# Will this change to a Trainium2 kernel pass its check?

The kernel runs 3 model parts in a row (beit, qwen317, starcoder3) on the 8 cores of one Trainium2 chip. It is written with Tile and Bass and kept as a source tree under src/, which a build step joins into one file. The check builds it, runs it in the instruction-level simulator with the race detector on, and compares the outputs with a reference. The source before the change passes.

## The change

~~~diff
--- a/src/beit/config.py
+++ b/src/beit/config.py
@@ -4,6 +4,6 @@
 EPS = 1e-6
 SCALE = 0.125
 ORDER = (3, 4, 0, 1, 2)
-UNITS = ((3, 1), (4, 1), (0, 3))
-UNIT_OF = (0, 1, 2, 2, 2)
+UNITS = ((3, 1), (4, 1), (0, 2), (2, 1))
+PLACE = ((0, 0), (1, 0), (2, 0), (2, 1), (3, 0))
 
--- a/src/beit/down.py
+++ b/src/beit/down.py
@@ -1,4 +1,4 @@
-from src.beit.config import KH, UNIT_OF
+from src.beit.config import KH, PLACE
 from src.beit.plan import W_DN
 from src.common import groups, parts, stream
 def emit(k, n, g, v, q):
@@ -11,6 +11,6 @@
     groups.tokens(k, [ps[:, 0:512], ps[:, 512:1024]], lambda kt: k["hidT"][:, n % 2, kt, :], lambda kt, h: k["b_wdn"][:, kt, h * 512 : h * 512 + 512], KH)
     sem, value = groups.free(g)
     parts.pack(k, ps, ("mm", g + 1), sem, q)
-    u, at = UNIT_OF[n], max(n - 2, 0) * 128
+    u, at = PLACE[n][0], PLACE[n][1] * 128
     parts.send(k, (sem, value + 2), q, k[f"bs{u}"][:, :, at : at + 128], f"x.s{u}")
 
--- a/src/beit/ln_in.py
+++ b/src/beit/ln_in.py
@@ -39,12 +39,9 @@
 def copy_out(k, i):
     out = k.ps[3][:].bitcast(BF)[:, (i % 2) * 1024 : (i % 2) * 1024 + 1024]
     dst = k["hc"][:, i].rearrange("p k t -> p (k t)")
-    if i % 2:
-        k.act.wait_ge(k.s["l.ev"], i)
-        after(k.act.copy(out=dst, in_=out), k.s["l.pe"], i + 1).then_inc(k.s["l.ev"], 1)
-    else:
-        k.dve.wait_ge(k.s["l.ev"], i)
-        after(k.dve.tensor_copy(out=dst, in_=out), k.s["l.pe"], i + 1).then_inc(k.s["l.ev"], 1)
+    eng, copy = (k.act, k.act.copy) if i == 3 else (k.dve, k.dve.tensor_copy)
+    eng.wait_ge(k.s["l.ev"], i)
+    after(copy(out=dst, in_=out), k.s["l.pe"], i + 1).then_inc(k.s["l.ev"], 1)
 def biases(k):
     pe = k.pe
     pe.wait_ge(k.s["c.gT"], 2)
@@ -60,8 +57,8 @@
     k.dve.wait_ge(k.s["l.fold"], 1)
     k.dve.tensor_scalar(out=k["bqs"][:], in0=k.ps[3][:, 512:513], scalar1=SCALE, scalar2=None, op0=ALU.mult)
     k.dve.tensor_copy(out=k["bcol"][:], in_=k.ps[3][:, 512:515]).then_inc(k.s["l.fold"], 1)
-def fold(k, kt, eng):
+def fold(k, kt):
     w, g = k["b_wqkv"][:, kt, :], k["gT"][:, kt : kt + 1]
-    i = k.act.activation(out=w, in_=w, func=ACTF.Copy, scale=g) if eng is k.act else k.pool.tensor_scalar(out=w, in0=w, scalar1=g, scalar2=None, op0=ALU.mult)
+    i = k.dve.tensor_scalar(out=w, in0=w, scalar1=g, scalar2=None, op0=ALU.mult) if kt < KT // 2 else k.act.activation(out=w, in_=w, func=ACTF.Copy, scale=g)
     after(i, k.s["l.fold"], 2).then_inc(k.s["l.fold"], 1)
 
--- a/src/beit/mid.py
+++ b/src/beit/mid.py
@@ -3,10 +3,10 @@
 from src.common.core import ALU
 from src.common.norms import STEPS
 from src.common.order import after
-from src.common.vectors import BLOCKS, gain
+from src.common.vectors import BEIT, gain
 def prepare(k):
     g = k.pool
-    g.wait_ge(k.s["c.vec"], 16 * BLOCKS)
+    g.wait_ge(k.s["c.vec"], 16 * BEIT)
     g.tensor_tensor(out=k["bl"][:], in0=gain(k, "beit_b_o"), in1=gain(k, "beit_ls_a"), op=ALU.mult).then_inc(k.s["o.pl"], 1)
     g.tensor_tensor(out=k["bm"][:], in0=gain(k, "beit_b_down"), in1=gain(k, "beit_ls_m"), op=ALU.mult).then_inc(k.s["o.pl"], 1)
     g.wait_ge(k.s["c.xo"], 128)
--- a/src/beit/oproj.py
+++ b/src/beit/oproj.py
@@ -1,4 +1,4 @@
-from src.beit.config import UNIT_OF
+from src.beit.config import PLACE
 from src.beit.plan import W_O
 from src.beit.scores import READ
 from src.common import parts, stream
@@ -10,6 +10,6 @@
         i = k.pe.matmul(k.ps[2][:, h * 512 : h * 512 + 512], k["mixT"][:, n % 2, :], k["b_wo"][:, h * 512 : h * 512 + 512], start=True, stop=True)
     i.then_inc(k.s["a.op"], 1)
     parts.pack(k, k.ps[2], ("a.op", n + 1), "r2", n)
-    u, at = UNIT_OF[n], max(n - 2, 0) * 128
+    u, at = PLACE[n][0], PLACE[n][1] * 128
     parts.send(k, ("r2", 2 * (READ + n + 1)), n, k[f"bs{u}"][:, :, at : at + 128], f"x.s{u}")
 
--- a/src/beit/plan.py
+++ b/src/beit/plan.py
@@ -13,12 +13,11 @@
 ]
 FFN = [("fc", (128, 2, KT, 128), BF), ("hid", (128, 2, HID), BF), ("hidT", (128, 2, KH, 128), BF)]
 SEMS = ("c.x0", "c.x1", "c.x2", "c.x3", "c.x4", "c.xo", "c.pb", "l.dv", "l.pl", "l.act", "l.pe", "l.ev", "l.fold", "q.pe", "a.sc", "a.mx", "a.av", "a.dv", "a.t1", "a.me", "a.op", "o.pl")
-FAR = tuple(f"x.s{n}" for n in range(3)) + tuple(f"x.g{n}" for n in range(3)) + ("x.y0",)
+FAR = tuple(f"x.s{n}" for n in range(4)) + tuple(f"x.g{n}" for n in range(4)) + ("x.y0",)
 def place(k):
     arena.place(k, WEIGHTS, arena.WA, arena.WB)
-    for n, (_, tiles) in enumerate(UNITS):
-        arena.place(k, [(f"fr{n}", (128, 8, tiles * 128), BF)], arena.AGX + 2 * n * arena.KIB, arena.RSX)
-        arena.place(k, [(f"bs{n}", (128, 8, tiles * 128), BF)], arena.RSX + 2 * n * arena.KIB, arena.PART)
+    for name, at, limit in (("fr", arena.AGX, arena.RSX), ("bs", arena.RSX, arena.PART)):
+        arena.place(k, [(f"{name}{n}", (128, 8, tiles * 128), BF) for n, (_, tiles) in enumerate(UNITS)], at, limit)
     arena.place(k, FIRST + ATTEND, arena.WD, arena.OWN)
     arena.place(k, FFN, arena.LIVE, arena.END)
 def loads(k):
--- a/src/beit/qkv.py
+++ b/src/beit/qkv.py
@@ -16,12 +16,11 @@
     last = TILES - 1 if not odd else TILES - 2
     sel, w = slice(odd, TILES, 2), (TILES - odd + 1) // 2
     src = lambda n: k.ps[n][:, odd * 512 : odd * 512 + w * 128].rearrange("p (i t) -> p i t", t=128)
-    for h in range(2):
-        e = slice(h * DH, h * DH + DH)
-        i = k.act.activation(out=k["qz"][e, h, sel, :], in_=src(0)[e], func=ACTF.Identity, bias=k["bqs"][e, :], scale=SCALE)
-        after(i, k.s["q.pe"], last + 1)
-    i.then_inc(k.s["r0"], 1)
+    i = k.act.activation(out=k["qz"][0:DH, 0, sel, :], in_=src(0)[0:DH], func=ACTF.Identity, bias=k["bqs"][0:DH, :], scale=SCALE)
+    after(i, k.s["q.pe"], last + 1).then_inc(k.s["r0"], 1)
+    i = k.dve.tensor_scalar(out=k["qz"][DH:128, 1, sel, :], in0=src(0)[DH:128], scalar1=SCALE, scalar2=k["bqs"][DH:128, :], op0=ALU.mult, op1=ALU.add)
+    after(i, k.s["q.pe"], last + 1).then_inc(k.s["r0"], 1)
     i = k.dve.tensor_scalar(out=k["kT"][:, sel, :], in0=src(1), scalar1=k["bcol"][:, 1:2], scalar2=None, op0=ALU.add)
-    after(i, k.s["q.pe"], last + 1).then_inc(k.s["r1"], 1)
-    after(k.act.copy(out=k["v"][:, sel, :], in_=src(2)), k.s["q.pe"], last + 1).then_inc(k.s["r2"], 1)
+    after(i, k.s["q.pe"], last + 1).then_inc(k.s["r1"], 2)
+    after(k.act.copy(out=k["v"][:, sel, :], in_=src(2)), k.s["q.pe"], last + 1).then_inc(k.s["r2"], 2)
 
--- a/src/beit/scores.py
+++ b/src/beit/scores.py
@@ -2,7 +2,7 @@
 from src.common.consts import FILLED
 from src.common.core import ACTF, ALU, AX
 from src.common.order import after
-READ = 1
+READ = 2
 def matmul(k, n, head):
     pe, ps, i = k.pe, k.ps[head], ORDER[n]
     pe.wait_ge(k.s[f"r{head}"], 2 * (READ + n))
--- a/src/beit/up.py
+++ b/src/beit/up.py
@@ -1,26 +1,27 @@
-from src.beit.config import HID, KH, KT, UNIT_OF
+from src.beit.config import HID, KH, KT, PLACE
 from src.beit.plan import W_UP
 from src.common import groups, stream, turn, unfold
 from src.common.core import ACTF
 from src.common.order import after
-def emit(k, n, g):
+def emit(k, n, g, w):
     if n >= 2:
         k.dve.wait_ge(k.s["mm"], UP_GROUP[n - 2] + 1)
-    at = max(n - 2, 0) * 128
-    unfold.emit(k, k["fc"][:, n % 2], k[f"fr{UNIT_OF[n]}"][:, :, at : at + 128], KT, f"x.g{UNIT_OF[n]}", 16)
+    (u, place), slot = PLACE[n], n % 2
+    at = place * 128
+    unfold.emit(k, k["fc"][:, slot], k[f"fr{u}"][:, :, at : at + 128], KT, f"x.g{u}", 16)
     groups.begin(k, g)
     out = groups.pair(k, g)[:, 0:HID]
     if n == 0:
         k.pe.wait_ge(k.s["c.row2"], 32)
     groups.add_row(k, out, k["row_beit_b_up"][:])
-    k.pe.wait_ge(k.s["uf"], n + 1)
+    k.pe.wait_ge(k.s["uf"], w + 1)
     before = (lambda kt: [stream.need(k, W_UP[kt // 4 * 2 + c]) for c in range(2)]) if n == 0 else None
-    groups.tokens(k, [out], lambda kt: k["fc"][:, n % 2, kt, :], lambda kt, _: k["b_wup"][:, kt, :], KT, False, before)
+    groups.tokens(k, [out], lambda kt: k["fc"][:, slot, kt, :], lambda kt, _: k["b_wup"][:, kt, :], KT, False, before)
     sem, value = groups.free(g)
     after(k.act.activation(out=k["hid"][:, n % 2, :], in_=out, func=ACTF.Gelu_apprx_tanh), k.s["mm"], g + 1).then_inc(k.s[sem], 2)
 def turn_hidden(k, n, g, v):
     sem, value = groups.free(g)
     k.pe.wait_ge(k.s[sem], value + 2)
     turn.emit(k, v, k["hidT"][:, n % 2].rearrange("p b t -> p (b t)"), k["hid"][:, n % 2, :], KH)
-UP_GROUP = (0, 1, 4, 5, 7)
+UP_GROUP = (0, 2, 4, 5, 16)
 
--- a/src/common/arena.py
+++ b/src/common/arena.py
@@ -2,7 +2,7 @@
 from src.common.core import BF, F32
 KIB = 1024
 CONST = 16512
-WA = CONST + 18 * KIB
+WA = CONST + 17 * KIB
 WB = WA + 24 * KIB
 WC = WB + 24 * KIB
 WD = WC + 12 * KIB
@@ -10,8 +10,8 @@
 AGX = OWN + 15 * KIB
 RSX = AGX + 18 * KIB
 PART = RSX + 16 * KIB
-LIVE = PART + 8 * KIB
-END = CONST + 207 * KIB
+LIVE = PART + 10 * KIB
+END = CONST + 207 * KIB + 512
 def size(shape, dtype):
     n = 4 if dtype == F32 else 2
     for d in shape[1:]:
--- a/src/common/consts.py
+++ b/src/common/consts.py
@@ -4,7 +4,7 @@
 SEMS = ("c.dve", "c.pool")
 TABLE = [
     ("ident", (128, 128), BF), ("anti", (128, 128), BF), ("mask", (128, 128), BF), ("same", (128, 16), F32), ("mean8", (128, 128), F32),
-    ("ones", (1, 512), BF), ("mhalf", (128, 4), F32), ("warm", (128, 512), BF),
+    ("ones", (1, 512), BF), ("mhalf", (128, 4), F32), ("warm", (128, 512), BF), ("tiny", (128, 8), F32),
 ]
 FILLED = 8
 def emit(k):
@@ -23,6 +23,8 @@
     after(v.tensor_reduce(out=k["same"][:], in_=ident, axis=AX.X, op=ALU.add), k.s["c.pool"], 1).then_inc(dv, 1)
     wide = k["same"][:].unsqueeze(1).to_broadcast([128, 8, 16])
     after(v.tensor_scalar(out=k["mean8"][:].rearrange("p (c t) -> p c t", t=16), in0=wide, scalar1=0.125, scalar2=None, op0=ALU.mult), dv, FILLED + 1).then_inc(dv, 1)
+def table(k, func):
+    k.act.activation(out=k["tiny"][:, 0:1], in_=k["mhalf"][:, 0:1], func=func)
 def busy(k, count, out):
     for _ in range(count):
         k.pe.matmul(out, k["warm"][:, 0:128], k["warm"][:], start=True, stop=True, skip_group_check=True)
--- a/src/common/groups.py
+++ b/src/common/groups.py
@@ -1,5 +1,5 @@
 from src.common.order import RING, after
-USED = 6
+USED = 7
 def pair(k, g):
     return k.ps[g % 3]
 def free(g):
--- a/src/common/order.py
+++ b/src/common/order.py
@@ -1,6 +1,6 @@
 GE = "sem-ge"
 RING = ("r0", "r1", "r2")
-PARTS = 4
+PARTS = 5
 SHARED = RING + ("mm", "tp", "tb", "uf", "ow.pe", "ow.dv", "ow.pl") + tuple(f"ls{n}" for n in range(PARTS)) + ("hs0", "hs1")
 def alloc(k, names):
     for n in names:
--- a/src/common/stream.py
+++ b/src/common/stream.py
@@ -2,12 +2,12 @@
 def alloc(k):
     for r in range(RING):
         k.s[f"w{r}"] = k.tc.alloc_semaphore(f"w{r}")
-def issue(k, first, loads):
+def issue(k, first, loads, depth):
     for n, (dst, src, guard) in enumerate(loads):
         load = first + n
         sem = k.s[f"w{load % RING}"]
-        if load >= RING:
-            k.sp.wait_ge(sem, 16 * (load // RING))
+        if load >= depth:
+            k.sp.wait_ge(k.s[f"w{(load - depth) % RING}"], 16 * ((load - depth) // RING + 1))
         for name, value in guard or ():
             k.sp.wait_ge(k.s[name], value)
         k.sp.dma_start(out=dst, in_=src).then_inc(sem, 16)
--- a/src/common/vectors.py
+++ b/src/common/vectors.py
@@ -3,12 +3,12 @@
     ("beit_b_o", 1), ("beit_ls_a", 1), ("beit_g_m", 1), ("beit_b_m", 1), ("beit_b_down", 1), ("beit_ls_m", 1),
     ("qwen317_g_a", 2), ("qwen317_g_m", 2), ("starcoder3_g_m", 3), ("starcoder3_b_m", 3), ("starcoder3_b_down", 3),
 ]
-BLOCKS = sum(h for _, h in VECS)
-WIDTH = 128 * BLOCKS
+WIDTH = 128 * sum(h for _, h in VECS)
+BEIT, LATER = 6, 13
 COLS = ("beit_g_a", "beit_b_a")
 ROWS = [("beit_b_q", 128), ("beit_b_k", 128), ("beit_b_v", 128), ("beit_b_up", 512), ("starcoder3_b_up", 768)]
 TABLE = [("gains", (128, WIDTH), BF), ("gab", (8, 256), BF), ("gT", (128, 8), F32), ("gqk", (128, 256), BF)] + [("row_" + n, (1, w), BF) for n, w in ROWS]
-SEMS = ("c.ga", "c.vec", "c.row", "c.row2", "c.pe", "c.gT", "c.gqk")
+SEMS = ("c.ga", "c.vec", "c.vec2", "c.row", "c.row2", "c.pe", "c.gT", "c.gqk")
 def at(name):
     start = 0
     for n, h in VECS:
@@ -22,13 +22,15 @@
 def load_columns(k, queue):
     for n, name in enumerate(COLS):
         queue.dma_start(out=k["gab"][:, n * 128 : n * 128 + 128], in_=k.ins[name].rearrange("(c j) -> c j", c=8)).then_inc(k.s["c.ga"], 16)
-def load_gains(k, queue):
+def load_gains(k, queue, layer, sem):
     for name, h in VECS:
-        start, _ = at(name)
-        src = k.ins[name].rearrange("(h c j) -> h c j", h=h, c=8)
-        for n in range(h):
-            wide = src[n].unsqueeze(1).to_broadcast([8, 16, 128])
-            queue.dma_start(out=k["gains"][:, start + n * 128 : start + n * 128 + 128], in_=wide).then_inc(k.s["c.vec"], 16)
+        if name.startswith(layer):
+            start, _ = at(name)
+            src = k.ins[name].rearrange("(h c j) -> h c j", h=h, c=8)
+            for n in range(h):
+                wide = src[n].unsqueeze(1).to_broadcast([8, 16, 128])
+                queue.dma_start(out=k["gains"][:, start + n * 128 : start + n * 128 + 128], in_=wide).then_inc(k.s[sem], 16)
+def load_head_gains(k, queue):
     for n, name in enumerate(("qwen317_g_qn", "qwen317_g_kn")):
         wide = k.ins[name].rearrange("(o d) -> o d", o=1).to_broadcast([128, 128])
         queue.dma_start(out=k["gqk"][:, n * 128 : n * 128 + 128], in_=wide).then_inc(k.s["c.gqk"], 16)
--- a/src/qwen317/gate_up.py
+++ b/src/qwen317/gate_up.py
@@ -21,5 +21,5 @@
     sem, value = groups.free(g)
     k.pe.wait_ge(k.s[sem], value + 2)
     turn.emit(k, v, k["qhidT"][:, j, half * 3 : half * 3 + 3, :].rearrange("p b t -> p (b t)"), k["qhid"][:, half, :], 3)
-QKV_GROUP = (8, 9)
+QKV_GROUP = (6, 8)
 
--- a/src/qwen317/ln_in.py
+++ b/src/qwen317/ln_in.py
@@ -1,7 +1,10 @@
 from src.common import exchange, norms
 from src.common.norms import STEPS
+from src.common.vectors import LATER
 from src.qwen317.config import EPS
 def stats(k, j, u):
+    if j == 0:
+        k.dve.wait_ge(k.s["c.vec2"], 16 * LATER)
     norms.rms_stats(k, u, k["y0"][:, 3 + j, :], 128)
 def mean(k, j, u):
     norms.rms_mean(k, u, EPS)
--- a/src/qwen317/plan.py
+++ b/src/qwen317/plan.py
@@ -17,7 +17,7 @@
     arena.place(k, [("q_wg", (128, KT, HID), BF), ("q_wu", (128, KT, HID), BF)], arena.WD, arena.OWN)
     arena.place(k, [("q_wdn", (128, KH, 2048), BF)], arena.WA, arena.WB)
     at = arena.place(k, FFN, arena.LIVE + 8 * arena.KIB, arena.END)
-    arena.place(k, [("qsil", (128, 2, HALF), F32)], at, arena.END)
+    arena.place(k, [("qsil", (128, 2, HALF), BF)], at, arena.END)
     arena.place(k, [("qp", (128, CHUNKS, HEADS, 256), BF)], arena.RSX + 14 * arena.KIB, arena.PART)
     arena.place(k, [(f"qr{j}", (128, 8, 256), BF) for j in range(CHUNKS)], arena.AGX + 10 * arena.KIB, arena.RSX)
     for j, at in ((0, 0), (1, 10)):
--- a/src/schedule.py
+++ b/src/schedule.py
@@ -1,6 +1,7 @@
 from src import setup
 from src.beit import down, ln_in, mid, mix, oproj, out, plan as beit, qkv, scores, up
 from src.common import arena, consts, order, stream, vectors
+from src.common.core import ACTF
 from src.qwen317 import down as q_down, gate_up, ln_in as q_in, mid as q_mid, mix as q_mix, oproj as q_oproj, out as q_out
 from src.qwen317 import plan as qwen, qkv as q_qkv, scores as q_scores, tables
 from src.starcoder3 import down as s_down, ln_in as s_in, out as s_out, plan as star, up as s_up
@@ -27,10 +28,10 @@
     k.pool.sem_inc(k.s["d." + name], 1)
 def body(k):
     first = setup.first_loads(k)
+    first = stream.issue(k, first, beit.loads(k)[4:] + qwen.loads(k), 4)
     setup.later_loads(k)
-    first = stream.issue(k, first, beit.loads(k)[4:] + qwen.loads(k))
-    first = stream.issue(k, first, qwen.loads_ffn(k, {0: [("a.op", 5), ("x.g1", 16)], 6: [("x.q1", 16)], 24: [("mm", 17), ("x.qf1", 16)]}))
-    stream.issue(k, first, star.loads(k, {0: [("mm", 20)], 18: [("mm", 26)]}))
+    first = stream.issue(k, first, qwen.loads_ffn(k, {0: [("a.op", 5)], 24: [("mm", 18)]}), 2)
+    stream.issue(k, first, star.loads(k, {0: [("mm", 20)], 18: [("mm", 26)]}), 4)
     consts.emit(k)
     beit_qkv(k)
     mid.prepare(k)
@@ -41,33 +42,34 @@
     qwen_ffn(k)
     star_layer(k)
     collected(k, "y2c1", "x.y2c1", 3)
-    for name, count in [("ys", 15), ("hs0", SENDS[0]), ("hs1", SENDS[1])] + [(f"ls{n}", 6) for n in range(4)]:
+    for name, count in [("ys", 15), ("hs0", SENDS[0]), ("hs1", SENDS[1])] + [(f"ls{n}", 24 // 5 + (n < 24 % 5)) for n in range(5)]:
         k.pool.wait_ge(k.s[name], 16 * count)
-SENDS = (5, 4)
+SENDS = (5, 5)
 def beit_qkv(k):
     k.pe.wait_ge(k.s["c.dve"], 1)
-    consts.busy(k, 12, k.ps[2][:, 512:1024])
+    consts.busy(k, 22, k.ps[2][:, 512:1024])
     vectors.columns(k)
-    ln_in.stats(k, 0)
+    consts.means(k)
+    for i in range(2):
+        ln_in.stats(k, i)
+        ln_in.normalize(k, i)
     ln_in.biases(k)
-    ln_in.stats(k, 1)
-    for i in range(2):
-        ln_in.normalize(k, i)
-        for kt in range(2):
-            ln_in.fold(k, 4 * i + 2 * kt, k.act)
-            ln_in.fold(k, 4 * i + 2 * kt + 1, k.pool)
+    for kt in range(8):
+        ln_in.fold(k, kt)
     ln_in.turn(k, 0)
     ln_in.copy_out(k, 0)
     ln_in.turn(k, 1)
     ln_in.copy_out(k, 1)
-    qkv.matmul(k, 0)
     for i in range(2, 5):
         ln_in.stats(k, i)
         ln_in.normalize(k, i)
+        qkv.matmul(k, i - 2)
         ln_in.turn(k, i)
-        ln_in.copy_out(k, i)
-        qkv.matmul(k, i - 1)
-    consts.means(k)
+        if i == 2:
+            ln_in.copy_out(k, 2)
+    ln_in.copy_out(k, 3)
+    ln_in.copy_out(k, 4)
+    qkv.matmul(k, 3)
     qkv.copy_out(k, 1)
     qkv.matmul(k, 4)
     qkv.copy_out(k, 0)
@@ -82,85 +84,94 @@
             mix.flip(k, n - 1)
         if n < 4:
             scores.soft(k, n + 1, 0)
+        if n == 3:
+            mid.mean(k, 0, 0)
         mix.turn_head(k, n, 0)
-        if n == 3:
-            mid.total(k, 0, 0)
-        if n == 4:
-            mid.gather(k, 0, 0, 0)
         if n:
             oproj.emit(k, n - 1)
+        if n == 4:
+            mid.mean(k, 1, 1)
         mix.turn_head(k, n, 1)
         if n < 4:
             scores.matmul(k, n + 1, 1)
             scores.soft(k, n + 1, 1)
+        if n == 2:
+            mid.total(k, 0, 0)
         if n == 3:
-            mid.mean(k, 0, 0)
-        if n == 4:
+            mid.gather(k, 0, 0, 0)
+        mix.emit(k, n)
+        if n == 3:
             mid.total(k, 1, 1)
-        mix.emit(k, n)
-    mid.mean(k, 1, 1)
+    consts.table(k, ACTF.Gelu_apprx_tanh)
+    mid.gather(k, 1, 1, 0)
+def beit_ffn(k):
+    up.emit(k, 0, 0, 0)
     mix.flip(k, 4)
     oproj.emit(k, 4)
-    mid.gather(k, 1, 1, 0)
-def beit_ffn(k):
+    up.turn_hidden(k, 0, 0, 10)
     mid.total(k, 2, 2)
-    up.emit(k, 0, 0)
+    down.emit(k, 0, 1, 10, 5)
+    up.emit(k, 1, 2, 1)
     mid.mean(k, 2, 2)
-    up.emit(k, 1, 1)
+    up.turn_hidden(k, 1, 2, 11)
     mid.gather(k, 2, 2, 1)
-    up.turn_hidden(k, 0, 0, 10)
-    down.emit(k, 0, 2, 10, 5)
-    up.turn_hidden(k, 1, 1, 11)
     down.emit(k, 1, 3, 11, 6)
-    up.emit(k, 2, 4)
-    up.emit(k, 3, 5)
     hand_over(k, 0, 3)
-    up.turn_hidden(k, 2, 4, 12)
     q_in.mean(k, 0, 3)
-    down.emit(k, 2, 6, 12, 7)
+    up.emit(k, 2, 4, 2)
     q_in.gather(k, 0, 3, 1)
     hand_over(k, 1, 4)
-    up.turn_hidden(k, 3, 5, 13)
-    up.emit(k, 4, 7)
+    up.emit(k, 3, 5, 3)
     q_in.mean(k, 1, 4)
+    up.turn_hidden(k, 2, 4, 12)
 def hand_over(k, j, u):
     out.total(k, j, u, True)
     out.collect(k, j, u)
     q_in.stats(k, j, u)
 def qwen_attention(k):
-    q_qkv.matmul(k, 0, 8, 5)
+    q_qkv.matmul(k, 0, 6, 4)
     q_in.gather(k, 1, 4, 2)
-    q_qkv.rotate(k, 0, 8)
+    q_qkv.rotate(k, 0, 6)
+    down.emit(k, 2, 7, 12, 7)
     q_qkv.scale(k, 0)
-    up.turn_hidden(k, 4, 7, 14)
-    q_qkv.matmul(k, 1, 9, 6)
-    q_qkv.turn_rows(k, 0, 15)
-    q_scores.matmul(k, 0, 10, 15)
-    q_qkv.rotate(k, 1, 9)
-    q_scores.exp(k, 0, 10)
-    down.emit(k, 3, 11, 13, 8)
-    q_mix.divide(k, 0, 10)
+    up.turn_hidden(k, 3, 5, 13)
+    q_qkv.turn_rows(k, 0, 14)
+    q_qkv.matmul(k, 1, 8, 5)
+    q_scores.matmul(k, 0, 9, 14)
+    q_qkv.rotate(k, 1, 8)
+    q_scores.exp(k, 0, 9)
+    mid.total(k, 3, 5)
+    q_mix.divide(k, 0, 9)
+    q_mix.emit(k, 0, 15, 10)
     q_qkv.scale(k, 1)
-    q_mix.emit(k, 0, 16, 12)
-    q_qkv.turn_rows(k, 1, 17)
-    q_scores.matmul(k, 1, 13, 17)
+    q_oproj.emit(k, 0, 0, 10, 11, 8)
+    mid.mean(k, 3, 5)
+    q_oproj.emit(k, 0, 1, 10, 12, 9)
+    q_qkv.turn_rows(k, 1, 16)
+    q_scores.matmul(k, 1, 13, 16)
     q_scores.exp(k, 1, 13)
-    q_oproj.emit(k, 0, 0, 12, 14, 9)
-    q_oproj.emit(k, 0, 1, 12, 15, 10)
+    mid.gather(k, 3, 5, 2)
+    down.emit(k, 3, 14, 13, 10)
     q_mix.divide(k, 1, 13)
-    down.emit(k, 4, 16, 14, 11)
-    q_mix.emit(k, 1, 18, 17)
-    q_oproj.emit(k, 1, 0, 17, 18, 12)
-    q_oproj.emit(k, 1, 1, 17, 19, 13)
-    for j, (u, sends) in enumerate(((5, 2), (6, 3))):
-        q_mid.total(k, j, u)
-        q_mid.mean(k, j, u)
-        q_mid.gather(k, j, u, sends)
+    q_mix.emit(k, 1, 17, 15)
+    up.emit(k, 4, 16, 6)
+    q_oproj.emit(k, 1, 0, 15, 17, 11)
+    q_oproj.emit(k, 1, 1, 15, 18, 12)
+    consts.table(k, ACTF.Silu)
+    q_mid.total(k, 0, 6)
+    q_mid.mean(k, 0, 6)
+    up.turn_hidden(k, 4, 16, 18)
+    q_mid.gather(k, 0, 6, 3)
+    down.emit(k, 4, 19, 18, 13)
+    gate_up.rows(k, 0)
+    q_mid.total(k, 1, 7)
+    q_mid.mean(k, 1, 7)
+    q_mid.gather(k, 1, 7, 3)
 def qwen_ffn(k):
-    gate_up.rows(k, 0)
     gate_up.emit(k, 0, 0, 20, 7)
-    out.total(k, 2, 7, False)
-    out.collect(k, 2, 7)
+    for n in (2, 3):
+        out.total(k, n, n + 6, False)
+        out.collect(k, n, n + 6)
     gate_up.emit(k, 0, 1, 21, 7)
     gate_up.rows(k, 1)
     gate_up.turn_hidden(k, 0, 0, 20, 19)
@@ -170,36 +181,36 @@
     q_down.emit(k, 0, 1, 24, 20, 15)
     gate_up.turn_hidden(k, 1, 0, 22, 21)
     gate_up.emit(k, 1, 1, 25, 8)
-    q_out.total(k, 0, 8)
-    q_out.collect(k, 0, 8)
-    s_in.stats(k, 0, 8)
+    q_out.total(k, 0, 10)
+    q_out.collect(k, 0, 10)
+    s_in.stats(k, 0, 10)
     gate_up.turn_hidden(k, 1, 1, 25, 22)
     collected(k, "y0", "x.y0", 5)
-    s_in.mean(k, 0, 8)
+    s_in.mean(k, 0, 10)
     q_down.emit(k, 1, 0, 26, 22, 16)
-    s_in.gather(k, 0, 8, 4)
+    s_in.gather(k, 0, 10, 4)
     q_down.emit(k, 1, 1, 27, 22, 17)
 def star_layer(k):
     s_up.rows(k, 0)
     s_up.emit(k, 0, 28, 9)
-    q_out.total(k, 1, 9)
-    q_out.collect(k, 1, 9)
-    s_in.stats(k, 1, 9)
+    q_out.total(k, 1, 11)
+    q_out.collect(k, 1, 11)
+    s_in.stats(k, 1, 11)
     s_up.turn_hidden(k, 0, 0, 28, 23)
-    s_in.mean(k, 1, 9)
+    s_in.mean(k, 1, 11)
     s_up.turn_hidden(k, 0, 1, 28, 24)
-    s_in.gather(k, 1, 9, 3)
+    s_in.gather(k, 1, 11, 4)
     s_down.emit(k, 0, 0, 29, 24, 18)
     s_down.emit(k, 0, 1, 30, 24, 19)
     s_down.emit(k, 0, 2, 31, 24, 20)
     s_up.rows(k, 1)
     s_up.emit(k, 1, 32, 10)
     collected(k, "y1", "x.y1", 4)
-    s_out.emit(k, 0, 10)
+    s_out.emit(k, 0, 12)
     s_up.turn_hidden(k, 1, 0, 32, 25)
     s_up.turn_hidden(k, 1, 1, 32, 26)
     for h in range(3):
         s_down.emit(k, 1, h, 33 + h, 26, 21 + h)
     collected(k, "y2c0", "x.y2c0", 3)
-    s_out.emit(k, 1, 11)
+    s_out.emit(k, 1, 13)
 
--- a/src/setup.py
+++ b/src/setup.py
@@ -23,17 +23,21 @@
     vectors.load_rows(k, k.act, QKV_ROWS, "c.row")
     ln_in.load(k, k.sp, (0, 1))
     weights = beit.loads(k)
-    first = stream.issue(k, 0, weights[0:3])
+    first = stream.issue(k, 0, weights[0:3], 6)
     ln_in.load(k, k.sp, (2, 3, 4))
     row = k.ins["beit_pos_bias"]
     for head in range(2):
         src = bass.AP(tensor=row, offset=head * 1279, ap=[[1, 128], [1, 1152]])
         k.sp.dma_start(out=k["pb"][:, head, :], in_=src).then_inc(k.s["c.pb"], 16)
-    return stream.issue(k, first, weights[3:4])
-def later_loads(k):
-    vectors.load_gains(k, k.sp)
+    first = stream.issue(k, first, weights[3:4], 6)
+    vectors.load_gains(k, k.sp, "beit", "c.vec")
     ln_in.load_owned(k, k.sp)
     vectors.load_rows(k, k.sp, [n for n, _ in vectors.ROWS if n not in QKV_ROWS], "c.row2")
+    return first
+def later_loads(k):
+    vectors.load_head_gains(k, k.sp)
     tables.load(k, k.sp)
+    for layer in ("qwen317", "starcoder3"):
+        vectors.load_gains(k, k.sp, layer, "c.vec2")
 QKV_ROWS = ("beit_b_q", "beit_b_k", "beit_b_v")
 
~~~

## Review

The change alters the arena, the part semaphores, the group numbers and the stream depth, with the order of emission in src/schedule.py. In what order does the unchanged schedule emit loads in its first 80 lines?

~~~text
$ cat -n src/schedule.py | sed -n '1,80p'
1	from src import setup
2	from src.beit import down, ln_in, mid, mix, oproj, out, plan as beit, qkv, scores, up
3	from src.common import arena, consts, order, stream, vectors
4	from src.qwen317 import down as q_down, gate_up, ln_in as q_in, mid as q_mid, mix as q_mix, oproj as q_oproj, out as q_out
5	from src.qwen317 import plan as qwen, qkv as q_qkv, scores as q_scores, tables
6	from src.starcoder3 import down as s_down, ln_in as s_in, out as s_out, plan as star, up as s_up
7	def run(k):
8	    nc = k.nc
9	    with arena.slab(nc):
10	        setup.place(k)
11	        setup.semaphores(k)
12	        done = {}
13	        with k.tc.tile_critical(name="stack", done=done):
14	            body(k)
15	            order.finish(k, k.s["d.end"])
16	            for name in ("y0", "y1"):
17	                done[(k.s["d." + name], 1)] = [k.dram[name][:, :]]
18	            for j in range(2):
19	                done[(k.s[f"d.y2c{j}"], 1)] = [k[f"y2g{j}"][:]]
20	            done[(k.s["d.end"], 5)] = [t[:] for name, t in k.t.items() if not name.startswith("y2g")] + [p[:] for p in k.ps]
21	        for n, name in enumerate(("y0", "y1")):
22	            nc.sync.dma_start(out=k.outs[n][:, :], in_=k.dram[name][:, :], max_dma_last_dim=2048)
23	        for j in range(2):
24	            nc.sync.dma_start(out=k.outs[2][j * 128 : j * 128 + 128, :], in_=k[f"y2g{j}"][:])
25	def collected(k, name, far, pieces):
26	    k.pool.wait_ge(k.s[far], 16 * pieces)
27	    k.pool.sem_inc(k.s["d." + name], 1)
28	def body(k):
29	    first = setup.first_loads(k)
30	    setup.later_loads(k)
31	    first = stream.issue(k, first, beit.loads(k)[4:] + qwen.loads(k))
32	    first = stream.issue(k, first, qwen.loads_ffn(k, {0: [("a.op", 5), ("x.g1", 16)], 6: [("x.q1", 16)], 24: [("mm", 17), ("x.qf1", 16)]}))
33	    stream.issue(k, first, star.loads(k, {0: [("mm", 20)], 18: [("mm", 26)]}))
34	    consts.emit(k)
35	    beit_qkv(k)
36	    mid.prepare(k)
37	    tables.emit(k)
38	    beit_attention(k)
39	    beit_ffn(k)
40	    qwen_attention(k)
41	    qwen_ffn(k)
42	    star_layer(k)
43	    collected(k, "y2c1", "x.y2c1", 3)
44	    for name, count in [("ys", 15), ("hs0", SENDS[0]), ("hs1", SENDS[1])] + [(f"ls{n}", 6) for n in range(4)]:
45	        k.pool.wait_ge(k.s[name], 16 * count)
46	SENDS = (5, 4)
47	def beit_qkv(k):
48	    k.pe.wait_ge(k.s["c.dve"], 1)
49	    consts.busy(k, 12, k.ps[2][:, 512:1024])
50	    vectors.columns(k)
51	    ln_in.stats(k, 0)
52	    ln_in.biases(k)
53	    ln_in.stats(k, 1)
54	    for i in range(2):
55	        ln_in.normalize(k, i)
56	        for kt in range(2):
57	            ln_in.fold(k, 4 * i + 2 * kt, k.act)
58	            ln_in.fold(k, 4 * i + 2 * kt + 1, k.pool)
59	    ln_in.turn(k, 0)
60	    ln_in.copy_out(k, 0)
61	    ln_in.turn(k, 1)
62	    ln_in.copy_out(k, 1)
63	    qkv.matmul(k, 0)
64	    for i in range(2, 5):
65	        ln_in.stats(k, i)
66	        ln_in.normalize(k, i)
67	        ln_in.turn(k, i)
68	        ln_in.copy_out(k, i)
69	        qkv.matmul(k, i - 1)
70	    consts.means(k)
71	    qkv.copy_out(k, 1)
72	    qkv.matmul(k, 4)
73	    qkv.copy_out(k, 0)
74	def beit_attention(k):
75	    for head in range(2):
76	        scores.matmul(k, 0, head)
77	        scores.soft(k, 0, head)
78	    for n in range(5):
79	        if n < 4:
80	            scores.matmul(k, n + 1, 0)
~~~

Lines 32 and 33 pass guards with their weight loads, and the change drops x.g1, x.q1 and x.qf1 from line 32. Which lines in src/common/arena.py set the offsets that the change shifts, and what does each place call check?

~~~text
$ grep -rnE . src/common/arena.py
1:from concourse import mybir
2:from src.common.core import BF, F32
3:KIB = 1024
4:CONST = 16512
5:WA = CONST + 18 * KIB
6:WB = WA + 24 * KIB
7:WC = WB + 24 * KIB
8:WD = WC + 12 * KIB
9:OWN = WD + 48 * KIB
10:AGX = OWN + 15 * KIB
11:RSX = AGX + 18 * KIB
12:PART = RSX + 16 * KIB
13:LIVE = PART + 8 * KIB
14:END = CONST + 207 * KIB
15:def size(shape, dtype):
16:    n = 4 if dtype == F32 else 2
17:    for d in shape[1:]:
18:        n *= d
19:    return n
20:def place(k, table, at, limit):
21:    for name, shape, dtype in table:
22:        k.t[name] = k.nc.alloc_sbuf_tensor_at(name, list(shape), dtype, offset=at)
23:        at += -(-size(shape, dtype) // 32) * 32
24:        assert at <= limit, (name, at, limit)
25:    return at
26:def banks(k):
27:    k.ps = [k.nc.alloc_psum_tensor(f"pair{p}", [128, 1024], F32) for p in range(4)]
28:def turn_bank(k, n):
29:    return k.ps[3][:].bitcast(BF)[:, 0:n]
30:def own_bank(k, a, b):
31:    return k.ps[3][:, 512 + a : 512 + b]
32:def own_rows(k, a, b):
33:    return k.ps[3][:].bitcast(BF)[:, 1024 + a : 1024 + b]
34:def slab(nc):
35:    return nc.sbuf_tensor("arena", [128, END - CONST], mybir.dt.uint8)
~~~

src/common/arena.py lines 4 to 14 hold the named offsets from CONST to END. Open hazards so far: arena ends, stream guards, norms slots. What do the helpers in src/common/norms.py increment per slot, and in what order do slots have to run?

~~~text
$ cat -n src/common/norms.py | sed -n '1,80p'
1	from src.common import arena
2	from src.common.core import ALU, BF, CORES, F32
3	from src.common.order import after
4	from src.common.vectors import gain
5	STEPS = 12
6	TABLE = [("st6", (128, 3, 18), F32), ("mv", (128, 3, 2), F32), ("sq", (128, 3), F32), ("ms", (128, 6), F32), ("mm", (128, 6), F32), ("ve", (128, 3), F32),
7	         ("rstd", (128, 3), F32), ("xa", (128, 384), F32), ("rows", (128, 384), BF), ("tmp", (128, 384), F32), ("hs", (128, 2, 384), BF)]
8	STATS = 384
9	def total(k, u, slots, w, recv, pieces, steps=1):
10	    k.pe.wait_ge(k.s["ow.dv"], STEPS * u)
11	    k.pe.wait_ge(k.s[recv], 16 * pieces)
12	    for r in range(CORES):
13	        i = k.pe.matmul(arena.own_bank(k, 0, w), k["ident"][:], slots[:, r, :], start=r == 0, stop=r == CORES - 1)
14	    i.then_inc(k.s["ow.pe"], steps)
15	def ln_stats(k, u, rows, blocks):
16	    v, dv, d, n = k.dve, k.s["ow.dv"], STEPS * u, len(rows)
17	    for r, x in enumerate(rows):
18	        for at, h in enumerate(blocks):
19	            i = after(v.bn_stats(out=k["st6"][:, r, at * 6 : at * 6 + 6], in_=x[:, h * 128 : h * 128 + 128]), dv, d + 2)
20	    i.then_inc(dv, 1)
21	    for r in range(n):
22	        i = after(v.bn_aggr(out=k["mv"][:, r, :], in_=k["st6"][:, r, 0 : 6 * len(blocks)]), dv, d + 3)
23	    i.then_inc(dv, 1)
24	    mean, var = k["mv"][:, 0:n, 0], k["mv"][:, 0:n, 1]
25	    after(v.tensor_tensor(out=k["sq"][:, 0:n], in0=mean, in1=mean, op=ALU.mult), dv, d + 4).then_inc(dv, 1)
26	    v.tensor_copy(out=k["ms"][:, 0:n], in_=mean)
27	    after(v.tensor_tensor(out=k["ms"][:, n : 2 * n], in0=k["sq"][:, 0:n], in1=var, op=ALU.add), dv, d + 5).then_inc(dv, 1)
28	def ln_mean(k, u, n, eps):
29	    v, dv, d = k.dve, k.s["ow.dv"], STEPS * u
30	    ps, mm = arena.own_bank(k, STATS, STATS + 2 * n), k["mm"]
31	    k.pe.wait_ge(dv, d + 6)
32	    k.pe.matmul(ps, k["mean8"][:], k["ms"][:, 0 : 2 * n], start=True, stop=True).then_inc(k.s["ow.pe"], 1)
33	    after(v.tensor_copy(out=mm[:, 0 : 2 * n], in_=ps), k.s["ow.pe"], 3 * u + 2).then_inc(dv, 1)
34	    after(v.tensor_tensor(out=k["sq"][:, 0:n], in0=mm[:, 0:n], in1=mm[:, 0:n], op=ALU.mult), dv, d + 7).then_inc(dv, 1)
35	    i = v.scalar_tensor_tensor(out=k["ve"][:, 0:n], in0=mm[:, n : 2 * n], scalar=eps, in1=k["sq"][:, 0:n], op0=ALU.add, op1=ALU.subtract)
36	    after(i, dv, d + 8).then_inc(dv, 1)
37	    power(k, u, n)
38	def power(k, u, n):
39	    i = k.pool.tensor_tensor(out=k["rstd"][:, 0:n], in0=k["ve"][:, 0:n], in1=k["mhalf"][:, 0:n], op=ALU.pow)
40	    after(i, k.s["ow.dv"], STEPS * u + 9).then_inc(k.s["ow.pl"], 1)
41	def ln_rows(k, u, rows, blocks, g, b):
42	    v, dv, w = k.dve, k.s["ow.dv"], 128 * len(blocks)
43	    for r, x in enumerate(rows):
44	        for at, h in enumerate(blocks):
45	            c = slice(at * 128, at * 128 + 128)
46	            i = v.scalar_tensor_tensor(out=k["xa"][:, r * w + at * 128 : r * w + at * 128 + 128], in0=x[:, h * 128 : h * 128 + 128], scalar=k["mm"][:, r : r + 1],
47	                                       in1=gain(k, g)[:, c], op0=ALU.subtract, op1=ALU.mult)
48	    i.then_inc(dv, 1)
49	    v.wait_ge(k.s["ow.pl"], u + 1)
50	    for r in range(len(rows)):
51	        c = slice(r * w, r * w + w)
52	        i = v.scalar_tensor_tensor(out=k["rows"][:, c], in0=k["xa"][:, c], scalar=k["rstd"][:, r : r + 1], in1=gain(k, b), op0=ALU.mult, op1=ALU.add)
53	        after(i, dv, STEPS * u + 10)
54	    i.then_inc(dv, 1)
55	def rms_stats(k, u, x, w):
56	    i = k.dve.scalar_tensor_tensor(out=k["tmp"][:, 0:w], in0=x, scalar=1.0 / w, in1=x, op0=ALU.mult, op1=ALU.mult, accum_out=k["ms"][:, 0:1])
57	    after(i, k.s["ow.dv"], STEPS * u + 2).then_inc(k.s["ow.dv"], 4)
58	def rms_mean(k, u, eps):
59	    ps = arena.own_bank(k, STATS, STATS + 1)
60	    k.pe.wait_ge(k.s["ow.dv"], STEPS * u + 6)
61	    k.pe.matmul(ps, k["mean8"][:], k["ms"][:, 0:1], start=True, stop=True).then_inc(k.s["ow.pe"], 1)
62	    i = k.dve.tensor_scalar(out=k["ve"][:, 0:1], in0=ps, scalar1=eps, scalar2=None, op0=ALU.add)
63	    after(i, k.s["ow.pe"], 3 * u + 2).then_inc(k.s["ow.dv"], 3)
64	    power(k, u, 1)
65	def rms_rows(k, u, x, blocks, g):
66	    k.dve.wait_ge(k.s["ow.pl"], u + 1)
67	    for at, h in enumerate(blocks):
68	        c = slice(at * 128, at * 128 + 128)
69	        i = k.dve.scalar_tensor_tensor(out=k["rows"][:, c], in0=x[:, h * 128 : h * 128 + 128], scalar=k["rstd"][:, 0:1], in1=gain(k, g)[:, c], op0=ALU.mult, op1=ALU.mult)
70	    i.then_inc(k.s["ow.dv"], 2)
71	def flip(k, u, blocks, sends):
72	    w = blocks * 128
73	    k.pe.wait_ge(k.s["ow.dv"], STEPS * u + 11)
74	    for h in range(blocks):
75	        i = k.pe.transpose(arena.own_rows(k, h * 128, h * 128 + 128), k["rows"][:, h * 128 : h * 128 + 128], k["ident"][:])
76	    i.then_inc(k.s["ow.pe"], 1)
77	    if sends:
78	        k.dve.wait_ge(k.s[f"hs{u % 2}"], 16 * sends)
79	    after(k.dve.tensor_copy(out=k["hs"][:, u % 2, 0:w], in_=arena.own_rows(k, 0, w)), k.s["ow.pe"], 3 * u + 3).then_inc(k.s["ow.dv"], 1)
80	    return k["hs"][:, u % 2, 0:w]
~~~

The printed norms helpers add 10 to ow.dv, from STEPS * u + 2 on, and 3 to ow.pe per slot in both forms; the new slots 0 to 13 run in rising order, each gather before the next total, with hs counts 0,0,1,1,2,2,3,3,4,4 fitting flip line 78. Where does src/beit/plan.py place its weights, and what do its loads guard?

~~~text
$ cat -n src/beit/plan.py | sed -n '1,31p'
1	from src.beit.config import HEADS, HID, KH, KT, T, TILES, UNITS
2	from src.common import arena, stream
3	from src.common.core import BF, F32
4	WEIGHTS = [("b_wqkv", (128, KT, 384), BF), ("b_wo", (128, 1024), BF), ("b_wup", (128, KT, HID), BF), ("b_wdn", (128, KH, 1024), BF)]
5	OWNED = [("xo", (128, TILES, 128), BF), ("xb", (128, TILES, 128), F32), ("y0", (128, TILES, 128), BF), ("bl", (128, 128), F32), ("bm", (128, 128), F32)]
6	FIRST = [
7	    ("x", (128, TILES, 1024), BF), ("xn", (128, 2, 1024), BF), ("hc", (128, TILES, KT, 128), BF), ("st12", (128, 2, 12), F32), ("mv2", (128, TILES, 2), F32),
8	    ("ve1", (128, TILES), F32), ("rs1", (128, TILES), F32), ("nm1", (128, TILES), F32), ("bT", (128, 8), BF), ("bcol", (128, 3), F32), ("bqs", (128, 1), F32),
9	]
10	ATTEND = [
11	    ("v", (128, TILES, 128), BF), ("qz", (128, HEADS, TILES, 128), BF), ("kT", (128, TILES, 128), BF), ("pb", (128, HEADS, 1152), BF), ("pt", (128, HEADS, T), BF),
12	    ("psum", (128, 2, HEADS), F32), ("rcp", (128, 2, HEADS), F32), ("mixn", (128, 2, 128), BF), ("mixT", (128, 2, 128), BF), ("nmax", (128, 2, HEADS), F32), ("p", (128, 2, HEADS, T), BF),
13	]
14	FFN = [("fc", (128, 2, KT, 128), BF), ("hid", (128, 2, HID), BF), ("hidT", (128, 2, KH, 128), BF)]
15	SEMS = ("c.x0", "c.x1", "c.x2", "c.x3", "c.x4", "c.xo", "c.pb", "l.dv", "l.pl", "l.act", "l.pe", "l.ev", "l.fold", "q.pe", "a.sc", "a.mx", "a.av", "a.dv", "a.t1", "a.me", "a.op", "o.pl")
16	FAR = tuple(f"x.s{n}" for n in range(3)) + tuple(f"x.g{n}" for n in range(3)) + ("x.y0",)
17	def place(k):
18	    arena.place(k, WEIGHTS, arena.WA, arena.WB)
19	    for n, (_, tiles) in enumerate(UNITS):
20	        arena.place(k, [(f"fr{n}", (128, 8, tiles * 128), BF)], arena.AGX + 2 * n * arena.KIB, arena.RSX)
21	        arena.place(k, [(f"bs{n}", (128, 8, tiles * 128), BF)], arena.RSX + 2 * n * arena.KIB, arena.PART)
22	    arena.place(k, FIRST + ATTEND, arena.WD, arena.OWN)
23	    arena.place(k, FFN, arena.LIVE, arena.END)
24	def loads(k):
25	    i, out = k.ins, []
26	    for n, name in enumerate(("q", "k", "v")):
27	        out.append((k["b_wqkv"][:, :, n * 128 : n * 128 + 128], i["beit_w_" + name].rearrange("(k p) n -> p k n", p=128), None))
28	    out.append((k["b_wo"][:], i["beit_w_o"][:, :], None))
29	    up, down = i["beit_w_up"].rearrange("(k p) n -> p k n", p=128), i["beit_w_down"].rearrange("(k p) n -> p k n", p=128)
30	    return out + stream.blocks(k["b_wup"], up, KT, 4, HID) + stream.blocks(k["b_wdn"], down, KH, KH, 1024)
31	W_QKV, W_O, W_UP, W_DN, W_END = range(0, 3), 3, range(4, 8), range(8, 12), 12
~~~

The placements and loads of the beit plan bear on the weight arenas. Where does src/qwen317/plan.py place its tiles over the same arenas, and in what order are its loads?

~~~text
$ cat -n src/qwen317/plan.py | sed -n '1,36p'
1	from src.common import arena, stream
2	from src.common.core import BF, F32
3	from src.qwen317.config import CHUNKS, D, HALF, HEADS, HID, KH, KT
4	TABLES = [("cos", (128, CHUNKS, 64), BF), ("sin", (128, CHUNKS, 64), BF), ("rot1", (128, CHUNKS, 384), BF), ("rot2", (128, CHUNKS, 384), BF)]
5	OWNED = [("qx2", (128, CHUNKS, 256), F32), ("y1", (128, CHUNKS, 256), BF)]
6	ATTEND = [
7	    ("qraw", (128, CHUNKS, 512), BF), ("qa", (128, CHUNKS, 384), BF), ("qb", (128, CHUNKS, 384), BF), ("qrow", (128, CHUNKS, 384), BF), ("qkT", (128, CHUNKS, 3, 128), BF),
8	    ("qpt", (128, 512), BF), ("qmixT", (128, 2, 256), BF),
9	    ("qsq", (128, 3, 128), BF), ("qsum", (128, CHUNKS, 2), F32), ("qrc", (128, CHUNKS, 2), F32), ("qss", (128, CHUNKS, 4), F32), ("qrs", (128, CHUNKS, 4), F32), ("qsc", (128, CHUNKS, 2), F32), ("qnm", (128, CHUNKS, 2), F32), ("qbi", (128, CHUNKS, 2), F32),
10	]
11	FFN = [("qc0", (128, KT, 128), BF), ("qc1", (128, KT, 128), BF), ("qhid", (128, 2, HALF), BF), ("qhidT", (128, 2, KH, 128), BF)]
12	SEMS = ("n.cs", "n.rot", "n.act", "n.dv", "n.pl", "n.ex", "n.pn")
13	FAR = ("x.q0", "x.q1", "x.qs0", "x.qs1", "x.qf0", "x.qf1", "x.y1")
14	def place(k):
15	    arena.place(k, ATTEND, arena.WC, arena.WD)
16	    arena.place(k, [("q_wqkv", (128, KT, 512), BF), ("q_wo", (128, HEADS, 2048), BF)], arena.WB, arena.WC)
17	    arena.place(k, [("q_wg", (128, KT, HID), BF), ("q_wu", (128, KT, HID), BF)], arena.WD, arena.OWN)
18	    arena.place(k, [("q_wdn", (128, KH, 2048), BF)], arena.WA, arena.WB)
19	    at = arena.place(k, FFN, arena.LIVE + 8 * arena.KIB, arena.END)
20	    arena.place(k, [("qsil", (128, 2, HALF), F32)], at, arena.END)
21	    arena.place(k, [("qp", (128, CHUNKS, HEADS, 256), BF)], arena.RSX + 14 * arena.KIB, arena.PART)
22	    arena.place(k, [(f"qr{j}", (128, 8, 256), BF) for j in range(CHUNKS)], arena.AGX + 10 * arena.KIB, arena.RSX)
23	    for j, at in ((0, 0), (1, 10)):
24	        arena.place(k, [(f"qs{j}", (128, 8, 256), BF)], arena.RSX + at * arena.KIB, arena.PART)
25	def loads(k):
26	    out = []
27	    for name, w, at, step in (("q", 256, 0, 4), ("k", 128, 256, 8), ("v", 128, 384, 8)):
28	        out += stream.blocks(k["q_wqkv"][:, :, at : at + w], weight(k, name), KT, step, w)
29	    return out + stream.blocks(k["q_wo"], weight(k, "o"), HEADS, HEADS, D, 512)
30	def loads_ffn(k, guards):
31	    gate, up = (stream.blocks(k[dst], weight(k, name), KT, 4, HID) for dst, name in (("q_wg", "gate"), ("q_wu", "up")))
32	    both = [x for n in range(0, len(gate), 3) for x in gate[n : n + 3] + up[n : n + 3]]
33	    return stream.guarded(both + stream.blocks(k["q_wdn"], weight(k, "down"), KH, KH, D), guards)
34	def weight(k, name):
35	    return k.ins["qwen317_w_" + name].rearrange("(k p) n -> p k n", p=128)
36	W_QKV, W_O, W_GU, W_DN, W_END = range(12, 20), range(20, 24), range(24, 48), range(48, 56), 56
~~~

src/qwen317/plan.py line 18 lays q_wdn over WA to WB, where src/beit/plan.py line 18 lays b_wqkv, b_wo, b_wup and b_wdn; the load guard becomes mm 18 while down.emit of tile 4 becomes group 19. Does src/common/groups.py raise mm once per group, and which pair and release does it give?

~~~text
$ cat -n src/common/groups.py | sed -n '1,18p'
1	from src.common.order import RING, after
2	USED = 6
3	def pair(k, g):
4	    return k.ps[g % 3]
5	def free(g):
6	    return RING[g % 3], 2 * (USED + g // 3)
7	def begin(k, g):
8	    sem, value = free(g)
9	    k.pe.wait_ge(k.s[sem], value)
10	def tokens(k, outs, lhs, rhs, kt, first=True, before=None):
11	    for i in range(kt):
12	        if before:
13	            before(i)
14	        for n, out in enumerate(outs):
15	            last = k.pe.matmul(out, lhs(i), rhs(i, n), start=first and i == 0, stop=i == kt - 1)
16	    last.then_inc(k.s["mm"], 1)
17	def add_row(k, out, row):
18	    k.pe.matmul(out, k["ones"][:, 0:128], row, start=True, stop=False)
~~~

The guard on q_wdn stands on the count of mm per group. How does src/common/stream.py cut a load list into blocks, attach the guards and order one load after another?

~~~text
$ cat -n src/common/stream.py | sed -n '1,20p'
1	RING = 6
2	def alloc(k):
3	    for r in range(RING):
4	        k.s[f"w{r}"] = k.tc.alloc_semaphore(f"w{r}")
5	def issue(k, first, loads):
6	    for n, (dst, src, guard) in enumerate(loads):
7	        load = first + n
8	        sem = k.s[f"w{load % RING}"]
9	        if load >= RING:
10	            k.sp.wait_ge(sem, 16 * (load // RING))
11	        for name, value in guard or ():
12	            k.sp.wait_ge(k.s[name], value)
13	        k.sp.dma_start(out=dst, in_=src).then_inc(sem, 16)
14	    return first + len(loads)
15	def blocks(dst, src, kt, step, width, cut=256):
16	    return [(dst[:, a : a + step, c : min(c + cut, width)], src[:, a : a + step, c : min(c + cut, width)], None) for a in range(0, kt, step) for c in range(0, width, cut)]
17	def guarded(loads, guards):
18	    return [(dst, src, guards.get(n)) for n, (dst, src, _) in enumerate(loads)]
19	def need(k, load):
20	    k.pe.wait_ge(k.s[f"w{load % RING}"], 16 * (load // RING + 1))
~~~

src/common/groups.py line 16 adds one to mm per tokens call; src/common/stream.py line 16 cuts q_wdn into 8 blocks, each over all rows KH and 256 columns. Which lines increment or wait on mm, and could any other line order the first q_wdn block behind group 19?

~~~text
$ grep -rnE '"mm"|groups\.tokens|b_wdn' src
src/starcoder3/down.py:11:    groups.tokens(k, [ps[:, 0:512], ps[:, 512:1024]], lambda kt: k["qhidT"][:, j, kt, :],
src/starcoder3/down.py:14:    parts.pack(k, ps, ("mm", g + 1), sem, q)
src/starcoder3/up.py:16:    groups.tokens(k, outs, lambda kt: k[f"sc{j}"][:, kt, :], lambda kt, n: k["s_wup"][:, kt, n * HALF : n * HALF + HALF], KT, False, before)
src/starcoder3/up.py:19:        after(k.act.activation(out=k["shid"][:, j, n, :], in_=out, func=ACTF.Gelu_apprx_tanh), k.s["mm"], g + 1).then_inc(k.s[sem], 1)
src/qwen317/down.py:11:    groups.tokens(k, [ps[:, 0:512], ps[:, 512:1024]], lambda kt: k["qhidT"][:, j, kt, :],
src/qwen317/down.py:14:    parts.pack(k, ps, ("mm", g + 1), sem, q)
src/qwen317/mix.py:28:    i.then_inc(k.s["mm"], 1)
src/qwen317/mix.py:30:    after(k.dve.tensor_copy(out=k["qmixT"][:, j, :], in_=ps[:, 0:256]), k.s["mm"], g + 1).then_inc(k.s[sem], 2)
src/qwen317/scores.py:14:    i.then_inc(k.s["mm"], 1)
src/qwen317/scores.py:16:    after(k.dve.tensor_reduce(out=k["qnm"][:, j, :], in_=s, axis=AX.X, op=ALU.max, negate=True), k.s["mm"], g + 1).then_inc(k.s["n.ex"], 1)
src/qwen317/qkv.py:14:    groups.tokens(k, [groups.pair(k, g)[:, 0:512]], lambda kt: k[f"qc{j}"][:, kt, :], lambda kt, _: k["q_wqkv"][:, kt, :], KT)
src/qwen317/qkv.py:20:    after(k.act.copy(out=raw, in_=ps[:, 0:512]), k.s["mm"], g + 1).then_inc(act, 1)
src/qwen317/gate_up.py:7:    k.dve.wait_ge(k.s["mm"], QKV_GROUP[j] + 1)
src/qwen317/gate_up.py:15:    groups.tokens(k, [ps[:, 0:HALF], ps[:, 512 : 512 + HALF]], lambda kt: k[f"qc{j}"][:, kt, :], lambda kt, n: weights[n][:, kt, c], KT, True, before)
src/qwen317/gate_up.py:17:    after(k.act.activation(out=k["qsil"][:, half, :], in_=ps[:, 0:HALF], func=ACTF.Silu), k.s["mm"], g + 1).then_inc(k.s[sem], 1)
src/qwen317/oproj.py:12:    groups.tokens(k, [ps[:, 0:512], ps[:, 512:1024]], lambda i: k["qmixT"][:, j, i * 128 : i * 128 + 128],
src/qwen317/oproj.py:15:    parts.pack(k, ps, ("mm", g + 1), sem, q)
src/schedule.py:32:    first = stream.issue(k, first, qwen.loads_ffn(k, {0: [("a.op", 5), ("x.g1", 16)], 6: [("x.q1", 16)], 24: [("mm", 17), ("x.qf1", 16)]}))
src/schedule.py:33:    stream.issue(k, first, star.loads(k, {0: [("mm", 20)], 18: [("mm", 26)]}))
src/common/groups.py:16:    last.then_inc(k.s["mm"], 1)
src/common/order.py:4:SHARED = RING + ("mm", "tp", "tb", "uf", "ow.pe", "ow.dv", "ow.pl") + tuple(f"ls{n}" for n in range(PARTS)) + ("hs0", "hs1")
src/common/norms.py:6:TABLE = [("st6", (128, 3, 18), F32), ("mv", (128, 3, 2), F32), ("sq", (128, 3), F32), ("ms", (128, 6), F32), ("mm", (128, 6), F32), ("ve", (128, 3), F32),
src/common/norms.py:30:    ps, mm = arena.own_bank(k, STATS, STATS + 2 * n), k["mm"]
src/common/norms.py:46:            i = v.scalar_tensor_tensor(out=k["xa"][:, r * w + at * 128 : r * w + at * 128 + 128], in0=x[:, h * 128 : h * 128 + 128], scalar=k["mm"][:, r : r + 1],
src/beit/down.py:11:    groups.tokens(k, [ps[:, 0:512], ps[:, 512:1024]], lambda kt: k["hidT"][:, n % 2, kt, :], lambda kt, h: k["b_wdn"][:, kt, h * 512 : h * 512 + 512], KH)
src/beit/down.py:13:    parts.pack(k, ps, ("mm", g + 1), sem, q)
src/beit/plan.py:4:WEIGHTS = [("b_wqkv", (128, KT, 384), BF), ("b_wo", (128, 1024), BF), ("b_wup", (128, KT, HID), BF), ("b_wdn", (128, KH, 1024), BF)]
src/beit/plan.py:30:    return out + stream.blocks(k["b_wup"], up, KT, 4, HID) + stream.blocks(k["b_wdn"], down, KH, KH, 1024)
src/beit/up.py:8:        k.dve.wait_ge(k.s["mm"], UP_GROUP[n - 2] + 1)
src/beit/up.py:18:    groups.tokens(k, [out], lambda kt: k["fc"][:, n % 2, kt, :], lambda kt, _: k["b_wup"][:, kt, :], KT, False, before)
src/beit/up.py:20:    after(k.act.activation(out=k["hid"][:, n % 2, :], in_=out, func=ACTF.Gelu_apprx_tanh), k.s["mm"], g + 1).then_inc(k.s[sem], 2)
~~~

mm rises solely with each group's own tokens, scores or mix line, so mm 18 ends at group 17 and leaves group 19 reading b_wdn; no other wait on mm orders that block. Next stands the memory hazard: WA drops one KiB, LIVE lies two KiB further past PART and END grows 512 bytes. Which tables are placed at CONST below WA, and against which limits?

~~~text
$ grep -rnE 'arena\.place|arena\.(CONST|WA|LIVE|END|PART|OWN|banks)|HID, |^KH|^KT|^HID|^D,|alloc_semaphore' src
src/starcoder3/config.py:1:D, HID = 3072, 768
src/starcoder3/config.py:3:KT, KH = 24, 6
src/starcoder3/plan.py:3:from src.starcoder3.config import CHUNKS, D, HID, KH, KT
src/starcoder3/plan.py:6:    arena.place(k, [("s_wup", (128, KT, HID), BF)], arena.WB, arena.WD)
src/starcoder3/plan.py:7:    arena.place(k, [("s_wdn", (128, 6, 3072), BF)], arena.WD, arena.OWN)
src/starcoder3/plan.py:8:    arena.place(k, [(f"sr{j}", (128, 8, 384), BF) for j in range(CHUNKS)], arena.AGX, arena.RSX)
src/starcoder3/plan.py:9:    arena.place(k, [(f"ss{j}", (128, 8, 384), BF) for j in range(CHUNKS)], arena.RSX + 4 * arena.KIB, arena.PART)
src/starcoder3/plan.py:10:    arena.place(k, [(f"sc{j}", (128, KT, 128), BF) for j in range(CHUNKS)], arena.LIVE, arena.LIVE + 12 * arena.KIB)
src/starcoder3/plan.py:11:    arena.place(k, [(f"y2g{j}", (128, D), BF) for j in range(CHUNKS)], arena.LIVE, arena.LIVE + 12 * arena.KIB)
src/starcoder3/plan.py:12:    arena.place(k, [("y2", (128, CHUNKS, 384), BF), ("shid", (128, CHUNKS, 2, 384), BF)], arena.WA, arena.WB)
src/qwen317/config.py:1:D, DH, HEADS, HID = 2048, 128, 2, 768
src/qwen317/config.py:3:KT, KH = 16, 6
src/qwen317/plan.py:3:from src.qwen317.config import CHUNKS, D, HALF, HEADS, HID, KH, KT
src/qwen317/plan.py:15:    arena.place(k, ATTEND, arena.WC, arena.WD)
src/qwen317/plan.py:16:    arena.place(k, [("q_wqkv", (128, KT, 512), BF), ("q_wo", (128, HEADS, 2048), BF)], arena.WB, arena.WC)
src/qwen317/plan.py:17:    arena.place(k, [("q_wg", (128, KT, HID), BF), ("q_wu", (128, KT, HID), BF)], arena.WD, arena.OWN)
src/qwen317/plan.py:18:    arena.place(k, [("q_wdn", (128, KH, 2048), BF)], arena.WA, arena.WB)
src/qwen317/plan.py:19:    at = arena.place(k, FFN, arena.LIVE + 8 * arena.KIB, arena.END)
src/qwen317/plan.py:20:    arena.place(k, [("qsil", (128, 2, HALF), F32)], at, arena.END)
src/qwen317/plan.py:21:    arena.place(k, [("qp", (128, CHUNKS, HEADS, 256), BF)], arena.RSX + 14 * arena.KIB, arena.PART)
src/qwen317/plan.py:22:    arena.place(k, [(f"qr{j}", (128, 8, 256), BF) for j in range(CHUNKS)], arena.AGX + 10 * arena.KIB, arena.RSX)
src/qwen317/plan.py:24:        arena.place(k, [(f"qs{j}", (128, 8, 256), BF)], arena.RSX + at * arena.KIB, arena.PART)
src/common/stream.py:4:        k.s[f"w{r}"] = k.tc.alloc_semaphore(f"w{r}")
src/common/order.py:7:        k.s[n] = k.tc.alloc_semaphore(n.replace(".", "_"))
src/common/order.py:10:        k.s[n] = k.tc.alloc_semaphore(n.replace(".", "_"), fresh=True)
src/beit/config.py:3:KT, KH = 8, 4
src/beit/plan.py:1:from src.beit.config import HEADS, HID, KH, KT, T, TILES, UNITS
src/beit/plan.py:18:    arena.place(k, WEIGHTS, arena.WA, arena.WB)
src/beit/plan.py:20:        arena.place(k, [(f"fr{n}", (128, 8, tiles * 128), BF)], arena.AGX + 2 * n * arena.KIB, arena.RSX)
src/beit/plan.py:21:        arena.place(k, [(f"bs{n}", (128, 8, tiles * 128), BF)], arena.RSX + 2 * n * arena.KIB, arena.PART)
src/beit/plan.py:22:    arena.place(k, FIRST + ATTEND, arena.WD, arena.OWN)
src/beit/plan.py:23:    arena.place(k, FFN, arena.LIVE, arena.END)
src/beit/up.py:1:from src.beit.config import HID, KH, KT, UNIT_OF
src/setup.py:8:    at = arena.place(k, consts.TABLE + vectors.TABLE + qwen.TABLES, arena.CONST, arena.WA)
src/setup.py:9:    arena.place(k, beit.OWNED + qwen.OWNED + norms.TABLE, arena.OWN, arena.AGX)
src/setup.py:10:    arena.place(k, parts.TABLE, arena.PART, arena.LIVE)
src/setup.py:14:    arena.banks(k)
~~~

src/setup.py line 8 places the constants from CONST against the limit WA. The qkv prologue order is open. Which counts do turn, biases, fold and copy_out in src/beit/ln_in.py wait for?

~~~text
$ cat -n src/beit/ln_in.py | sed -n '12,66p'
12	    x = k.ins["beit_x"].rearrange("(i t) (c j) -> c t i j", i=TILES, c=8)
13	    for c in range(8):
14	        queue.dma_start(out=k["xo"][c * 16 : c * 16 + 16, :, :], in_=x[c, bass.ds(pid * 16, 16), :, :]).then_inc(k.s["c.xo"], 16)
15	def stats(k, i):
16	    v, g, dv, pl, d = k.dve, k.pool, k.s["l.dv"], k.s["l.pl"], 4 * i
17	    st = k["st12"][:, i % 2, :]
18	    for n in range(2):
19	        after(v.bn_stats(out=st[:, n * 6 : n * 6 + 6], in_=k["x"][:, i, n * 512 : n * 512 + 512]), k.s[f"c.x{i}"], 16).then_inc(dv, 1)
20	    after(v.bn_aggr(out=k["mv2"][:, i, :], in_=st), dv, d + 2).then_inc(dv, 1)
21	    after(v.tensor_scalar(out=k["ve1"][:, i : i + 1], in0=k["mv2"][:, i, 1:2], scalar1=EPS, scalar2=None, op0=ALU.add), dv, d + 3).then_inc(dv, 1)
22	    nm, rs = k["nm1"][:, i : i + 1], k["rs1"][:, i : i + 1]
23	    after(g.tensor_scalar(out=nm, in0=k["mv2"][:, i, 0:1], scalar1=-1.0, scalar2=None, op0=ALU.mult), dv, d + 3).then_inc(pl, 1)
24	    after(g.tensor_tensor(out=rs, in0=k["ve1"][:, i : i + 1], in1=k["mhalf"][:, 0:1], op=ALU.pow), dv, d + 4).then_inc(pl, 1)
25	    after(g.tensor_tensor(out=nm, in0=nm, in1=rs, op=ALU.mult), pl, 3 * i + 2).then_inc(pl, 1)
26	def normalize(k, i):
27	    if i >= 2:
28	        k.act.wait_ge(k.s["l.pe"], i - 1)
29	    a = k.act.activation(out=k["xn"][:, i % 2, :], in_=k["x"][:, i, :], func=ACTF.Identity, bias=k["nm1"][:, i : i + 1], scale=k["rs1"][:, i : i + 1])
30	    after(a, k.s["l.pl"], 3 * i + 3).then_inc(k.s["l.act"], 1)
31	def turn(k, i):
32	    k.pe.wait_ge(k.s["l.act"], i + 1)
33	    if i >= 2:
34	        k.pe.wait_ge(k.s["l.ev"], i - 1)
35	    out = k.ps[3][:].bitcast(BF)[:, (i % 2) * 1024 : (i % 2) * 1024 + 1024]
36	    for kt in range(KT):
37	        t = k.pe.transpose(out[:, kt * 128 : kt * 128 + 128], k["xn"][:, i % 2, kt * 128 : kt * 128 + 128], k["ident"][:])
38	    t.then_inc(k.s["l.pe"], 1)
39	def copy_out(k, i):
40	    out = k.ps[3][:].bitcast(BF)[:, (i % 2) * 1024 : (i % 2) * 1024 + 1024]
41	    dst = k["hc"][:, i].rearrange("p k t -> p (k t)")
42	    if i % 2:
43	        k.act.wait_ge(k.s["l.ev"], i)
44	        after(k.act.copy(out=dst, in_=out), k.s["l.pe"], i + 1).then_inc(k.s["l.ev"], 1)
45	    else:
46	        k.dve.wait_ge(k.s["l.ev"], i)
47	        after(k.dve.tensor_copy(out=dst, in_=out), k.s["l.pe"], i + 1).then_inc(k.s["l.ev"], 1)
48	def biases(k):
49	    pe = k.pe
50	    pe.wait_ge(k.s["c.gT"], 2)
51	    for load in W_QKV:
52	        stream.need(k, load)
53	    pe.wait_ge(k.s["c.row"], 48)
54	    for n, row in enumerate(("row_beit_b_q", "row_beit_b_k", "row_beit_b_v")):
55	        out = k.ps[3][:, 512 + n : 513 + n]
56	        for kt in range(KT):
57	            pe.matmul(out, k["b_wqkv"][:, kt, n * 128 : n * 128 + 128], k["bT"][:, kt : kt + 1], start=kt == 0, stop=False, skip_group_check=True)
58	        i = pe.matmul(out, k[row][:], k["ones"][:, 0:1], start=False, stop=True, skip_group_check=True)
59	    i.then_inc(k.s["l.fold"], 1)
60	    k.dve.wait_ge(k.s["l.fold"], 1)
61	    k.dve.tensor_scalar(out=k["bqs"][:], in0=k.ps[3][:, 512:513], scalar1=SCALE, scalar2=None, op0=ALU.mult)
62	    k.dve.tensor_copy(out=k["bcol"][:], in_=k.ps[3][:, 512:515]).then_inc(k.s["l.fold"], 1)
63	def fold(k, kt, eng):
64	    w, g = k["b_wqkv"][:, kt, :], k["gT"][:, kt : kt + 1]
65	    i = k.act.activation(out=w, in_=w, func=ACTF.Copy, scale=g) if eng is k.act else k.pool.tensor_scalar(out=w, in0=w, scalar1=g, scalar2=None, op0=ALU.mult)
66	    after(i, k.s["l.fold"], 2).then_inc(k.s["l.fold"], 1)
~~~

The prologue shows turn of tile 1 waiting only for l.act 2, while biases leave DVE reads of ps[3] columns 512 to 514 before it; both lie in the same half. The remaining question on this hazard is what PE waits for in the qkv matmul of the prologue. Which lines of src/beit/qkv.py wait on l.fold and l.ev?

~~~text
$ grep -rnE . src/beit/qkv.py
1:from src.beit.config import DH, KT, SCALE, TILES
2:from src.common.core import ACTF, ALU
3:from src.common.order import after
4:def matmul(k, i):
5:    pe, c = k.pe, slice(i % 2 * 512 + i // 2 * 128, i % 2 * 512 + i // 2 * 128 + 128)
6:    pe.wait_ge(k.s["l.ev"], i + 1)
7:    if i == 0:
8:        pe.wait_ge(k.s["l.fold"], 2 + KT)
9:    for n in range(3):
10:        for kt in range(KT):
11:            w, h = k["b_wqkv"][:, kt, n * 128 : n * 128 + 128], k["hc"][:, i, kt, :]
12:            lhs, rhs = (w, h) if n < 2 else (h, w)
13:            t = pe.matmul(k.ps[n][:, c], lhs, rhs, start=kt == 0, stop=kt == KT - 1, skip_group_check=True)
14:    t.then_inc(k.s["q.pe"], 1)
15:def copy_out(k, odd):
16:    last = TILES - 1 if not odd else TILES - 2
17:    sel, w = slice(odd, TILES, 2), (TILES - odd + 1) // 2
18:    src = lambda n: k.ps[n][:, odd * 512 : odd * 512 + w * 128].rearrange("p (i t) -> p i t", t=128)
19:    for h in range(2):
20:        e = slice(h * DH, h * DH + DH)
21:        i = k.act.activation(out=k["qz"][e, h, sel, :], in_=src(0)[e], func=ACTF.Identity, bias=k["bqs"][e, :], scale=SCALE)
22:        after(i, k.s["q.pe"], last + 1)
23:    i.then_inc(k.s["r0"], 1)
24:    i = k.dve.tensor_scalar(out=k["kT"][:, sel, :], in0=src(1), scalar1=k["bcol"][:, 1:2], scalar2=None, op0=ALU.add)
25:    after(i, k.s["q.pe"], last + 1).then_inc(k.s["r1"], 1)
26:    after(k.act.copy(out=k["v"][:, sel, :], in_=src(2)), k.s["q.pe"], last + 1).then_inc(k.s["r2"], 1)
~~~

PE waits for l.fold solely in qkv.matmul of tile 0, after turn of tile 1 in the new order. Open remain SBUF top and the remaining unread files. Does the check on the changed kernel report the race that the prologue and the q_wdn guard leave?

## Verdict

1. The change reorders the prologue, moves the down group of tile 4 to 19, and loosens load guards.
2. q_wdn (src/qwen317/plan.py 18) lies over the beit weights at WA (src/beit/plan.py 18). b_wdn starts at 6144+2048+8192=16384; q_wdn row 4 starts at 4*4096=16384. src/common/stream.py 16 gives its first block all six rows. Old guard mm 17 followed down group 16. New guard mm 18 covers groups 0 to 17, yet down.emit(4) is group 19 and still reads b_wdn; mm 20 is needed.
3. biases reads ps[3] columns 512 to 514 on DVE (src/beit/ln_in.py 61-62); turn(1) writes the same half (line 35), waiting for l.act 2 (line 32). Formerly fold on ACT waited for l.fold 2 before normalize(1), covering turn(1). Now both normalizes precede the folds, and PE first waits for l.fold in qkv.matmul(0), after turn(1).
4. Closed: hs counts, ow steps of the printed helpers (src/common/norms.py), constants (16288 of 17408 bytes).
5. Open: sbuf_top against END 228992; turn, unfold and exchange unread.
6. Weighing most: steps 2 and 3, each an unordered write against a read. Result: data race.

Forecast: data race.

## The check

~~~text
tile_stack_beit_qwen317_starcoder3.py: 44 modules, 1275 lines
E   concourse.bass_interp.WorkerRaceCondition: Worker process crashed during simulation: 1 (exit code 1), 2 (exit code 1), 3 (exit code 1), 4 (exit code 1), 5 (exit code 1), 6 (exit code 1), 7 (exit code 1), 8 (exit code 1)
E   Worker 1 raised bass_rust.PsumBankConflict: PSUM bank conflict (core 0): PE WRITE(pair3) and the earlier DVE READ(pair3) both use PSUM bank 7, partitions 0-31, and nothing orders them: the earlier instruction is DVE instruction #22 and engine PE is only synchronized with DVE instructions through #20. Two engines may not access one 2048-byte PSUM bank within the same 32-partition quadrant at the same time, reads included and whether or not their bytes overlap (here partitions 0-127 on DVE and 0-127 on PE): the bank is one single-ported RAM per partition and the hardware does not arbitrate. On trn2 the NEFF runs to completion and NRT reports TRAINIUM_NC_ERROR_TYPE_PSUM_COLLISION (NRT_EXEC_COMPLETED_WITH_ERR, code 1004), a colliding read can return corrupted data and a colliding Activation or DVE write is mostly dropped; measured for every pairing of a PE write, an Activation read or write and a DVE read or write in one block, clean across quadrants and across banks. Order the two with a semaphore wait, or put them on different banks. (neuron-cc's scheduler fences such pairs, in a p
E   Prior Instruction I-534 : DVE TensorCopy out=[dt.float32@timed_kernel/bcol_156_set:[[3, 128], [1, 3]]] in=[dt.float32@pair3_set+512:[[1024, 128], [1, 3]]]  update:S[l_fold]++1 layer=timed_kernel
E   Current Instruction I-555 :  PE Matmult wait:S[l_act]>=2 out=[dt.bfloat16@pair3_set+1024:[[2048, 128], [1, 128]]] in=[dt.bfloat16@timed_kernel/ident_94_set:[[128, 128], [1, 128]], dt.bfloat16@timed_kernel/xn_148_set+1024:[[2048, 128], [1, 128]]] start_tensor_calc=True stop_tensor_calc=True is_transpose=True tile_size=(128, 128) tile_position=(0, 0)  layer=timed_kernel
E   Prior READ AP: PhysicalAccessPattern(ap=[[1024, 128], [1, 3]], offset=512, dtype=dt.float32, dynamic_ap_info=None, memref='pair3', memsetref='pair3_set', shape_register=None, bass_ap=None)
E   Current WRITE AP: PhysicalAccessPattern(ap=[[2048, 128], [1, 128]], offset=1024, dtype=dt.bfloat16, dynamic_ap_info=None, memref='pair3', memsetref='pair3_set', shape_register=None, bass_ap=None)
E   Prior Instruction Traceback:
E     File "test_sim_stack_beit_qwen317_starcoder3.py", line 1161, in test_tile_stack_beit_qwen317_starcoder3
E       _rtest()
E     File "test_sim_stack_beit_qwen317_starcoder3.py", line 867, in test_tile_stack_beit_qwen317_starcoder3
E       _ret = tile_stack_beit_qwen317_starcoder3_kernel(tc, ins, outs)
E     File "src/main.py:12, in tile_stack_beit_qwen317_starcoder3_kernel
E       schedule__run(common_core__Core(tc, ins, outs))
E     File "src/schedule.py:15, in schedule__run
E       schedule__body(k)
E     File "src/schedule.py:36, in schedule__body
E       schedule__beit_qkv(k)
E     File "src/schedule.py:56, in schedule__beit_qkv
E       beit_ln_in__biases(k)
E     File "src/beit/ln_in.py:59, in beit_ln_in__biases
E       k.dve.tensor_copy(out=k["bcol"][:], in_=k.ps[3][:, 512:515]).then_inc(k.s["l.fold"], 1)
E   Current Instruction Traceback:
E     File "test_sim_stack_beit_qwen317_starcoder3.py", line 1161, in test_tile_stack_beit_qwen317_starcoder3
E       _rtest()
E     File "test_sim_stack_beit_qwen317_starcoder3.py", line 867, in test_tile_stack_beit_qwen317_starcoder3
E       _ret = tile_stack_beit_qwen317_starcoder3_kernel(tc, ins, outs)
E     File "src/main.py:12, in tile_stack_beit_qwen317_starcoder3_kernel
E       schedule__run(common_core__Core(tc, ins, outs))
E     File "src/schedule.py:15, in schedule__run
E       schedule__body(k)
E     File "src/schedule.py:36, in schedule__body
E       schedule__beit_qkv(k)
E     File "src/schedule.py:61, in schedule__beit_qkv
E       beit_ln_in__turn(k, 1)
E     File "src/beit/ln_in.py:37, in beit_ln_in__turn
E       t = k.pe.transpose(out[:, kt * 128 : kt * 128 + 128], k["xn"][:, i % 2, kt * 128 : kt * 128 + 128], k["ident"][:])
E   (The other workers' errors are in this exception's `raised`, and on stderr.)
1 failed
~~~

## Finding the cause

The check answered with the race of step 3: PE's transpose of tile 1 writes PSUM bank 7 while the copy into bcol is unordered before it. The q_wdn guard was not reached by that run. Do a wait for l.fold 2 before turn of tile 1, and mm 20 for q_wdn, clear both?

The message names a PSUM bank conflict on bank 7: the DVE copy of ps[3] columns 512 to 514 into bcol (src/beit/ln_in.py:59) and the PE transpose of tile 1 (line 37), which waits for l.act 2 alone. In the old schedule a fold on ACT waited for l.fold 2 before normalize(1), so l.act 2 implied the DVE read. The changed src/schedule.py puts both normalizes before biases and folds, which takes that order away; turn(1) at line 61 precedes qkv.matmul(0), where PE first waits for l.fold. Read beside it, not reported: the guard mm 18 in src/schedule.py frees q_wdn's bytes although down group 19 still reads b_wdn there; the patch therefore sets mm 20 as well.

~~~diff
--- a/src/beit/ln_in.py
+++ b/src/beit/ln_in.py
@@ -30,6 +30,8 @@
     after(a, k.s["l.pl"], 3 * i + 3).then_inc(k.s["l.act"], 1)
 def turn(k, i):
     k.pe.wait_ge(k.s["l.act"], i + 1)
+    if i == 1:
+        k.pe.wait_ge(k.s["l.fold"], 2)
     if i >= 2:
         k.pe.wait_ge(k.s["l.ev"], i - 1)
     out = k.ps[3][:].bitcast(BF)[:, (i % 2) * 1024 : (i % 2) * 1024 + 1024]
--- a/src/schedule.py
+++ b/src/schedule.py
@@ -30,7 +30,7 @@
     first = setup.first_loads(k)
     first = stream.issue(k, first, beit.loads(k)[4:] + qwen.loads(k), 4)
     setup.later_loads(k)
-    first = stream.issue(k, first, qwen.loads_ffn(k, {0: [("a.op", 5)], 24: [("mm", 18)]}), 2)
+    first = stream.issue(k, first, qwen.loads_ffn(k, {0: [("a.op", 5)], 24: [("mm", 20)]}), 2)
     stream.issue(k, first, star.loads(k, {0: [("mm", 20)], 18: [("mm", 26)]}), 4)
     consts.emit(k)
     beit_qkv(k)
~~~

The bank 7 conflict should go, since PE then waits for the DVE read that raises l.fold to 2. The q_wdn loads then follow group 19. The check likely passes; an unread part of the exchange or unfold code is the remaining doubt.

~~~text
tile_stack_beit_qwen317_starcoder3.py: 44 modules, 1277 lines
Relative error of output 0 in the simulator: 3.380e-03
Relative error of output 1 in the simulator: 4.868e-03
Relative error of output 2 in the simulator: 5.451e-03
1 passed
~~~

The fix was run again with one part left out at a time (lines of the changed kernel):
- src/beit/ln_in.py:33: needed; without it: E   concourse.bass_interp.WorkerRaceCondition: Worker process crashed during simulation: 1 (exit code 1), 2 (exit code 1), 3 (exit code 1), 4 (exit code 1), 5 (exit code 1), 6 (exit code 1), 7 (exit c
- src/schedule.py:33: needed; without it: E   concourse.bass_interp.WorkerRaceCondition: Worker process crashed during simulation: 1 (exit code 1), 2 (exit code 1), 3 (exit code 1), 4 (exit code 1), 5 (exit code 1), 6 (exit code 1), 7 (exit c

## Why

The changed src/schedule.py emits both normalizes before biases and the folds. Before, a fold on ACT waited for l.fold 2 ahead of normalize(1), so PE's wait for l.act 2 in turn(1) also covered DVE's copy from pair3 into bcol. In the changed order nothing covered it, and the check raised PsumBankConflict on bank 7. Separately, the q_wdn loads waited for mm 18 while down.emit(4), group 19, still reads b_wdn in overlapping bytes. With l.fold 2 awaited in turn(1) and mm 20 for q_wdn the check passed; leaving out either gave WorkerRaceCondition, cut before a tile is named, so the q_wdn pairing rests on source lines. The kernel held where PE's wait, directly or through ACT, covered DVE's read and q_wdn waited past beit's last down group; it failed where either was missing.

Read before the verdict: src/schedule.py:1-80, src/common/norms.py:1-80, src/beit/plan.py:1-31, src/qwen317/plan.py:1-36, src/common/groups.py:1-18, src/common/stream.py:1-20, src/beit/ln_in.py:12-66.
